# Will this change to a Trainium2 kernel pass its check?

The kernel runs 3 model parts in a row (beit, dsv2, gptneo) on the 8 cores of one Trainium2 chip. It is written with Tile and Bass and kept as a source tree under src/, which a build step joins into one file. The check builds it, runs it in the instruction-level simulator with the race detector on, and compares the outputs with a reference. The source before the change passes.

## The change

~~~diff
--- a/src/beit/stages.py
+++ b/src/beit/stages.py
@@ -45,10 +45,9 @@
     nc, tc, arena, c, s, t = k.nc, k.tc, k.arena, k.c, k.s, k.b
     done = {}
     with tc.tile_critical(name="beit_in", done=done):
-        nc.sync.wait_ge(s.pe, 1)
         sp = k.load(done, "dsv2.wqr", "dsv2.wqr")
         sp = stream.own(nc, s, done, dsv2_loads.own_tiles(k.d, k.ins, k.on_sp), k.d.wkvo, sp)
-        k.load(done, "beit.wo", "dsv2.grow", sp)
+        k.load(done, "beit.wo", "dsv2.lift", sp)
         warm(nc, arena, c, 5, 12)
         at = norm_in.run(nc, arena, c, t, s)
         done.update({(s.dve, at[2] - 1): [c.cols_a[:]], (s.dve, at[2]): [c.cols_b[:]]})
@@ -68,7 +67,7 @@
         with tc.tile_critical(name="beit_out", done=done):
             stream.behind(nc, t.mixr[:])
             k.load(done, "beit.wup", "beit.wdn")
-            warm(nc, arena, c, 6, 11)
+            warm(nc, arena, c, 6, 13)
             at = out_proj.project(nc, arena, c, t, s)
             warm(nc, arena, c, 6, 12)
             at = out_proj.norm(nc, arena, c, t, s, at)
--- a/src/common/order.py
+++ b/src/common/order.py
@@ -1,9 +1,9 @@
 ORDER = (
     "beit.x0", "beit.x1", "beit.x2", "beit.x3", "beit.wq", "beit.wk", "beit.wv", "beit.hank0", "beit.hank1",
-    "dsv2.wqr", "beit.wo", "beit.bor", "beit.lsr", "dsv2.cos", "dsv2.sin", "dsv2.grow",
+    "dsv2.wqr", "beit.wo", "beit.bor", "beit.lsr", "dsv2.cos", "dsv2.sin", "dsv2.grow", "dsv2.lift",
     "beit.wup", "beit.wdn",
     "dsv2.wg0",
-    "dsv2.lift", "gptneo.k0", "gptneo.k1", "dsv2.wo", "dsv2.wu0",
+    "gptneo.k0", "gptneo.k1", "dsv2.wo", "dsv2.wu0",
     "dsv2.wu4", "dsv2.wg2", "dsv2.wu2", "dsv2.wg1", "dsv2.wu1", "dsv2.sg1", "dsv2.su1", "dsv2.wd0", "dsv2.wd1", "dsv2.wd2", "dsv2.wd3",
     "gptneo.wk", "gptneo.wv",
     "gptneo.wq", "gptneo.v0", "gptneo.v1", "gptneo.wo",
--- a/src/dsv2/finish.py
+++ b/src/dsv2/finish.py
@@ -18,7 +18,7 @@
         nc.vector.wait_ge(*mark)
     return mark
 def add_up_on_pe(nc, arena, c, t, h, n, bank):
-    part, own, rows = {2: (t.yall2, t.y1n2, t.x2n[:, 2, 0:128]), 3: (t.yall3, t.y1n3, t.x2n[:, 2, 128:256])}[n]
+    part, own, rows = {1: (t.yall1, t.y1n1, t.x2n[:, 1, :]), 2: (t.yall2, t.y1n2, t.x2n[:, 2, 0:128]), 3: (t.yall3, t.y1n3, t.x2n[:, 2, 128:256])}[n]
     y = arena.bank(bank, part.shape[2])
     nc.vector.wait_ge(*h.mark("pe", accumulate(nc, y, ((c.eye[:], part[:, r, :]) for r in range(8)))))
     return h.mark("dve", nc.vector.tensor_tensor(own[:], y, rows, ALU.add))
--- a/src/dsv2/stages.py
+++ b/src/dsv2/stages.py
@@ -17,7 +17,7 @@
         done = {}
         with tc.tile_critical(name="dsv2_entry", done=done):
             nc.sync.wait_ge(s.pe, 3)
-            k.load(done, "dsv2.lift", "dsv2.wu0")
+            k.load(done, "gptneo.k0", "dsv2.wu0")
             warm(nc, arena, c, 1, 3)
             at = latents.norm(nc, arena, c, t, s)
             query.piece(nc, arena, t, 0)
@@ -43,20 +43,20 @@
                                  c.eye, c.ones, c.mask, *arena.banks])
         for n, (dst, src) in enumerate(zip((t.mix0, t.mix1, t.mix2, t.mix3), mix.sent(t))):
             gather(cc, n, dst[:], src[:])
-        gptneo.keys(k, 0)
+        for h in range(2):
+            gptneo.keys(k, h)
 def experts(k):
     nc, tc, arena, c, s, t = k.nc, k.tc, k.arena, k.c, k.s, k.d
     with tc.collective(replica_groups=EVERY, shared_outs=[x[:] for x in (*hidden.landed(t), t.ssall)], sems=5) as cc:
         done = {}
         with tc.tile_critical(name="dsv2_out", done=done):
-            warm(nc, arena, c, 3, 4)
+            warm(nc, arena, c, 3, 3)
             at = out_proj.run(nc, arena, c, t, s)
             done.update({(s.dve, 6): [t.xgs0[:]], (s.dve, 7): [t.xgs1[:]], (s.dve, 9): [t.xgs2[:]], (s.dve, 10): [t.xgs3[:]], (s.dve, 11): [t.x2T[:]]})
             settle(done, s, at, [t.wo, t.mix0, t.mix1, t.mix2, t.mix3, *landing(k), t.mine, t.resid, t.residg, c.cols_b, c.ones, c.eye,
                                  *[arena.banks[i] for i in (0, 1, 3, 4, 5)]])
         for n, (dst, src) in enumerate(zip(hidden.landed(t), out_proj.sent(t))):
             gather(cc, n, dst[:], src[:])
-        gptneo.keys(k, 1)
         done = {}
         with tc.tile_critical(name="dsv2_ss", done=done):
             at = out_proj.squares(nc, arena, c, t, s)
--- a/src/gptneo/stages.py
+++ b/src/gptneo/stages.py
@@ -31,20 +31,20 @@
         nc.vector.wait_ge(*of_q)
         nc.vector.wait_ge(*of_rst)
         of_qb = qkv.query(nc, arena, t, h)
-        summed1 = add_up(nc, d, h, d.yall1, 1)
         tile.fill(14)
         of_k, of_v = (qkv.project(nc, arena, t, h, s, name) for name in ("wk", "wv"))
         nc.vector.wait_ge(*of_k)
         of_prod = qkv.key(nc, arena, t, h)
         nc.vector.wait_ge(*of_v)
         of_vn = qkv.value(nc, arena, t, h)
+        summed1 = add_up_on_pe(nc, arena, c, d, h, 1, 0)
         k.tile = tile
-        for q in range(3):
+        for q in (1, 2):
             finish(done, tile.free[q], arena.banks[q])
         finish(done, tile.free[1], tile.sent(0))
         finish(done, tile.free[2], tile.sent(1))
-        finish(done, summed, d.yall0, d.y1n0, t.xb)
-        finish(done, summed1, d.yall1, d.y1n1, d.four, d.x2n)
+        finish(done, summed, d.yall0, d.y1n0, d.four, t.xb)
+        finish(done, summed1, d.yall1, d.y1n1, d.x2n, arena.banks[0])
         finish(done, of_rst, arena.banks[6])
         finish(done, of_qb, t.qb, t.qf, arena.banks[4])
         finish(done, of_prod, t.kn, t.prod, arena.banks[5])
~~~

## Review

The diff moves the load of dsv2.lift earlier, drops a wait on s.pe in beit_in, moves the second gptneo.keys, and sums yall1 on the PE into bank 0. It moves gptneo.keys from the experts collective to the one before. What do the lines of src/dsv2/stages.py show around both places?

~~~text
$ cat -n src/dsv2/stages.py | sed -n '1,80p'
1	from contextlib import contextmanager
2	from src.beit import stages as beit
3	from src.beit.finish import row_tiles as beit_rows
4	from src.common import stream
5	from src.common.counts import Counts, finish
6	from src.common.exchange import EVERY, gather, scatter
7	from src.common.sems import settle
8	from src.common.warm import warm
9	from src.dsv2 import attention as mix
10	from src.dsv2.start import landing
11	from src.dsv2.config import PARTS
12	from src.dsv2 import down as out_sums, experts as hidden, finish as total, latents, lift, out_proj, query
13	from src.gptneo import stages as gptneo
14	def attention(k):
15	    nc, tc, arena, c, s, t = k.nc, k.tc, k.arena, k.c, k.s, k.d
16	    with tc.collective(replica_groups=EVERY, shared_outs=[x[:] for x in (t.lat, t.mix0, t.mix1, t.mix2, t.mix3)], sems=5) as cc:
17	        done = {}
18	        with tc.tile_critical(name="dsv2_entry", done=done):
19	            nc.sync.wait_ge(s.pe, 3)
20	            k.load(done, "dsv2.lift", "dsv2.wu0")
21	            warm(nc, arena, c, 1, 3)
22	            at = latents.norm(nc, arena, c, t, s)
23	            query.piece(nc, arena, t, 0)
24	            query.piece(nc, arena, t, 1)
25	            at = latents.turn(nc, arena, c, t, s, at)
26	            done[(s.dve, at[2])] = [t.lsrc[:], arena.banks[0][:], arena.banks[7][:]]
27	            query.piece(nc, arena, t, 2)
28	            at = query.roots(nc, arena, c, t, s, at)
29	            done[(s.dve, at[2])] = [arena.banks[3][:]]
30	            at = query.last_piece(nc, arena, t, s, at)
31	            settle(done, s, at, [t.wqc, t.latn, t.ktmp, t.krot, t.kcs, t.small, *landing(k), t.rall, t.rq, t.qn, t.qr, t.qtab,
32	                                 c.eye, c.ones, c.ones32, c.cols_b, c.eps6, *[arena.banks[i] for i in (1, 2, 4, 5)]])
33	        gather(cc, 4, beit.flat(t.lat), t.lsrc[:].rearrange("p k c -> p (k c)"))
34	        beit.rows(k)
35	        done = {}
36	        with tc.tile_critical(name="dsv2_mix", done=done):
37	            warm(nc, arena, c, 1, 4)
38	            at = lift.run(nc, arena, c, t, s)
39	            at, left = mix.run(nc, arena, c, t, s, at)
40	            for n, x in enumerate(mix.sent(t)):
41	                finish(done, (s.act, left[n]), x)
42	            settle(done, s, at, [t.lat, t.latv, t.lift, t.kn, t.v, t.qn, t.qr, t.p, t.pt, t.small,
43	                                 c.eye, c.ones, c.mask, *arena.banks])
44	        for n, (dst, src) in enumerate(zip((t.mix0, t.mix1, t.mix2, t.mix3), mix.sent(t))):
45	            gather(cc, n, dst[:], src[:])
46	        gptneo.keys(k, 0)
47	def experts(k):
48	    nc, tc, arena, c, s, t = k.nc, k.tc, k.arena, k.c, k.s, k.d
49	    with tc.collective(replica_groups=EVERY, shared_outs=[x[:] for x in (*hidden.landed(t), t.ssall)], sems=5) as cc:
50	        done = {}
51	        with tc.tile_critical(name="dsv2_out", done=done):
52	            warm(nc, arena, c, 3, 4)
53	            at = out_proj.run(nc, arena, c, t, s)
54	            done.update({(s.dve, 6): [t.xgs0[:]], (s.dve, 7): [t.xgs1[:]], (s.dve, 9): [t.xgs2[:]], (s.dve, 10): [t.xgs3[:]], (s.dve, 11): [t.x2T[:]]})
55	            settle(done, s, at, [t.wo, t.mix0, t.mix1, t.mix2, t.mix3, *landing(k), t.mine, t.resid, t.residg, c.cols_b, c.ones, c.eye,
56	                                 *[arena.banks[i] for i in (0, 1, 3, 4, 5)]])
57	        for n, (dst, src) in enumerate(zip(hidden.landed(t), out_proj.sent(t))):
58	            gather(cc, n, dst[:], src[:])
59	        gptneo.keys(k, 1)
60	        done = {}
61	        with tc.tile_critical(name="dsv2_ss", done=done):
62	            at = out_proj.squares(nc, arena, c, t, s)
63	            done[(s.dve, 2)] = [t.x2T[:]]
64	            settle(done, s, at, [t.sq, t.ssrow, c.ones, c.eye, arena.banks[2], arena.banks[3]])
65	        gather(cc, 4, t.ssall[:], t.ssrow[:], "R p c -> S (R p) c")
66	    done = {}
67	    with tc.tile_critical(name="dsv2_x2rows", done=done):
68	        at = total.residual_rows(nc, arena, c, t, s)
69	        settle(done, s, at, [t.x2T, t.x2n, c.eye32, arena.banks[5], arena.banks[6]])
70	    done = {}
71	    with tc.tile_critical(name="dsv2_join", done=done):
72	        for n, x in enumerate(hidden.landed(t)):
73	            out = (t.xg0, t.xg1)[n % 2][:, :, PARTS[n // 2]]
74	            (nc.scalar.copy(out, x[:]) if n % 2 else nc.vector.tensor_copy(out, x[:])).then_inc((s.dve, s.act)[n % 2], 1)
75	        done.update({(s.dve, 1): [t.x0[:]], (s.act, 1): [t.x1[:]], (s.dve, 2): [t.x2[:], t.xg0[:]], (s.act, 2): [t.x3[:], t.xg1[:]]})
76	    done = {}
77	    with tc.tile_critical(name="dsv2_up", done=done):
78	        stream.behind(nc, t.x0[:])
79	        k.load(done, "dsv2.wu4", "gptneo.wv")
80	        warm(nc, arena, c, 7, 3)
~~~

The diff also changes the last stages. What do the lines of src/gptneo/stages.py show for keys, add_up, the banks and finish?

~~~text
$ cat -n src/gptneo/stages.py | sed -n '1,79p'
1	from src.common.counts import Counts, finish
2	from src.common.exchange import gather
3	from src.common.sems import settle
4	from src.dsv2.down import Rows
5	from src.dsv2.finish import add_up, add_up_on_pe
6	from src.gptneo import attention as mix
7	from src.gptneo import norm, out_proj, qkv, weights
8	def keys(k, h):
9	    nc, arena, c, s, t = k.nc, k.arena, k.c, k.s, k.g
10	    done = {}
11	    with k.tc.tile_critical(name=f"gptneo_keys{h}", done=done):
12	        at = weights.turn_keys(nc, arena, c, t, s, h)
13	        settle(done, s, at, [t.kp, c.eye, *[arena.banks[i] for i in weights.BANKS]])
14	def begin(k):
15	    nc, arena, c, s, t, d, h, done = k.nc, k.arena, k.c, k.s, k.g, k.d, Counts(k.s), {}
16	    with k.tc.tile_critical(name="gptneo_qkv", done=done):
17	        nc.scalar.preload_act_table_set("natural_log_exp_and_others")
18	        tile = Rows(nc, arena, d, h, 2)
19	        norm.bias(nc, c, t, h)
20	        of_x = norm.sum_up(nc, arena, c, t, d, h)
21	        tile.fill(3)
22	        total = norm.over_features(nc, arena, c, h, 5, t.xT, of_x)
23	        of_hg, of_sq = norm.centre(nc, arena, c, t, h, total)
24	        tile.fill(4)
25	        nc.tensor.wait_ge(*of_hg)
26	        of_q = qkv.project(nc, arena, t, h, s, "wq")
27	        var = norm.over_features(nc, arena, c, h, 6, t.sq, of_sq)
28	        of_rst = norm.root(nc, arena, c, t, h, var)
29	        out_proj.base(nc, c, t, h)
30	        summed = add_up(nc, d, h, d.yall0, 0)
31	        nc.vector.wait_ge(*of_q)
32	        nc.vector.wait_ge(*of_rst)
33	        of_qb = qkv.query(nc, arena, t, h)
34	        summed1 = add_up(nc, d, h, d.yall1, 1)
35	        tile.fill(14)
36	        of_k, of_v = (qkv.project(nc, arena, t, h, s, name) for name in ("wk", "wv"))
37	        nc.vector.wait_ge(*of_k)
38	        of_prod = qkv.key(nc, arena, t, h)
39	        nc.vector.wait_ge(*of_v)
40	        of_vn = qkv.value(nc, arena, t, h)
41	        k.tile = tile
42	        for q in range(3):
43	            finish(done, tile.free[q], arena.banks[q])
44	        finish(done, tile.free[1], tile.sent(0))
45	        finish(done, tile.free[2], tile.sent(1))
46	        finish(done, summed, d.yall0, d.y1n0, t.xb)
47	        finish(done, summed1, d.yall1, d.y1n1, d.four, d.x2n)
48	        finish(done, of_rst, arena.banks[6])
49	        finish(done, of_qb, t.qb, t.qf, arena.banks[4])
50	        finish(done, of_prod, t.kn, t.prod, arena.banks[5])
51	        finish(done, of_vn, t.vn, t.rst, arena.banks[7])
52	        settle(done, s, h.last(), [d.y16all, d.hid, d.wd, t.xT, t.cen, t.hg, t.sq, t.wq, t.wk, t.wv,
53	                                   c.eye, c.ones, c.cols_a, c.cols_b, c.eps5])
54	def attend(k):
55	    nc, arena, c, s, t, d, h, done = k.nc, k.arena, k.c, k.s, k.g, k.d, Counts(k.s), {}
56	    with k.tc.tile_critical(name="gptneo_mix", done=done):
57	        tile, tile.h = k.tile, h
58	        of_sc = mix.scores(nc, arena, c, t, h, lambda: tile.fill(1))
59	        of_p, of_diag = mix.softmax(nc, arena, c, t, h, of_sc)
60	        tile.fill(6)
61	        of_mix = mix.mix(nc, arena, c, t, h, s, of_p, of_diag)
62	        of_os = out_proj.share(nc, arena, t, h, s, of_mix)
63	        finish(done, add_up_on_pe(nc, arena, c, d, h, 2, 1), d.yall2, d.y1n2, arena.banks[1])
64	        finish(done, tile.free[3], tile.sent(1), arena.banks[3])
65	        finish(done, of_os, t.os)
66	        settle(done, s, h.last(), [t.qb, t.prod, t.kp, t.sT, t.small, t.pe, t.p, t.diag, t.pT, t.vp, t.vn, t.mix, t.wo, d.x2n, d.hid, d.wd,
67	                                   c.eye, c.eye32, c.ones32, *[arena.banks[i] for i in (4, 5, 6, 7)]])
68	def sent(k, cc):
69	    t = k.g
70	    gather(cc, 9, t.oall[:], t.os[:].rearrange("p t j -> p (t j)"))
71	def seed(k):
72	    out_proj.seed(k.nc, k.arena, k.c, k.g)
73	    return [k.g.xb, k.c.eye32, k.arena.banks[6], k.arena.banks[7]]
74	def output(k):
75	    arena, s, t, h, done = k.arena, k.s, k.g, Counts(k.s), {}
76	    with k.tc.tile_critical(name="gptneo_out", done=done):
77	        out_proj.run(k.nc, arena, k.c, t, h)
78	        settle(done, s, h.last(), [t.oall, t.o, k.c.eye, arena.banks[6], arena.banks[7]])
79	    k.nc.scalar.dma_start(k.outs[2][:, :].flatten().rearrange("(b p f) -> p b f", b=2, p=128), t.o[:])
~~~

begin builds Rows from src/dsv2/down.py. When is each bank of that tile written and read, and what does tile.free hold?

~~~text
$ cat -n src/dsv2/down.py | sed -n '1,43p'
1	import concourse.bass as bass
2	from concourse import mybir
3	from src.common.order import NUMBER
4	from src.common.pe import accumulate
5	from src.common.sems import RING
6	from src.dsv2.config import HID_TILES
7	ALU = mybir.AluOpType
8	def last_tokens(nc, arena, t, s, pid):
9	    out = arena.bank(4, 256)
10	    for part in ("wd0", "wd1", "wd2", "wd3"):
11	        load = NUMBER["dsv2." + part]
12	        nc.tensor.wait_ge(s.ring[load % RING], 16 * (load // RING + 1))
13	    for j in range(16):
14	        mm = accumulate(nc, out[:, j * 16:(j + 1) * 16],
15	                        ((t.wd[0:n, kk, j * 128:(j + 1) * 128], t.hid[0:n, kk, 368:384]) for kk, n in enumerate(HID_TILES)))
16	    mm.then_inc(s.pe, 1)
17	    nc.vector.wait_ge(s.pe, 1)
18	    nc.vector.tensor_copy(t.y16s[:], out.rearrange("p (j t) -> p j t", j=16)).then_inc(s.dve, 1)
19	    own = t.y16s[:, bass.ds(pid * 2, 2), :]
20	    nc.gpsimd.wait_ge(s.dve, 1)
21	    nc.gpsimd.tensor_tensor(own, own, t.x2T[:, :, 368:384], ALU.add).then_inc(s.pool, 1)
22	    return 1, 0, 1, 1
23	class Rows:
24	    def __init__(self, nc, arena, t, h, a):
25	        self.nc, self.arena, self.t, self.h, self.a = nc, arena, t, h, a
26	        self.todo = [(q, kk) for q in range(4) for kk in range(7)]
27	        self.free = []
28	    def fill(self, n=28):
29	        nc, t, h = self.nc, self.t, self.h
30	        for q, kk in self.todo[:n]:
31	            k, bank = HID_TILES[kk], self.arena.bank(q)
32	            mm = nc.tensor.matmul(bank, t.hid[0:k, kk, self.a * 128:(self.a + 1) * 128], self.features(t.wd[0:k, kk, :], q),
33	                                  start=kk == 0, stop=kk == 6)
34	            if kk == 6:
35	                nc.scalar.wait_ge(*h.mark("pe", mm))
36	                dst = self.features(self.sent()[:], q) if self.a < 2 else self.sent(q // 2)[:, :, q % 2 * 64:q % 2 * 64 + 64]
37	                self.free.append(h.mark("act", nc.scalar.copy(dst, bank if self.a < 2 else bank.rearrange("p (s c) -> p s c", s=8))))
38	        del self.todo[:n]
39	    def features(self, x, q):
40	        return x[:, q * 512:(q + 1) * 512] if self.a < 2 else x.rearrange("p (s n c) -> p n s c", s=8, n=4)[:, q, :, :]
41	    def sent(self, half=0):
42	        t = self.t
43	        return (t.ysrc0, t.ysrc1, (t.ysrc2, t.ysrc3)[half])[self.a]
~~~

The diff adds entry 1 to add_up_on_pe. What do add_up, add_up_on_pe and residual_rows of src/dsv2/finish.py wait on?

~~~text
$ cat -n src/dsv2/finish.py | sed -n '1,24p'
1	from concourse import mybir
2	from src.common.pe import accumulate, empty, turn
3	ALU = mybir.AluOpType
4	def residual_rows(nc, arena, c, t, s):
5	    blocks = [t.x2T[:, m, a * 128:(a + 1) * 128] for a in range(3) for m in range(2)]
6	    turn(nc, arena.bank(5), blocks[0:4], c.eye32).then_inc(s.pe, 1)
7	    turn(nc, arena.bank(6), blocks[4:6], c.eye32).then_inc(s.pe, 1)
8	    nc.vector.wait_ge(s.pe, 1)
9	    empty(nc, s, False, t.x2n[:, 0:2, :], arena.bank(5).rearrange("p (a c) -> p a c", a=2))
10	    nc.scalar.wait_ge(s.pe, 2)
11	    empty(nc, s, True, t.x2n[:, 2, :], arena.bank(6, 256))
12	    return 2, 1, 1, 0
13	def add_up(nc, t, h, part, a):
14	    four, own = t.four, (t.y1n0, t.y1n1, t.y1n2)[a]
15	    for out, x, y in ((four[:], part[:, 0:4, :], part[:, 4:8, :]), (four[:, 0:2, :], four[:, 0:2, :], four[:, 2:4, :]),
16	                      (four[:, 2, :], four[:, 0, :], t.x2n[:, a, :]), (own[:], four[:, 1, :], four[:, 2, :])):
17	        mark = h.mark("dve", nc.vector.tensor_tensor(out, x, y, ALU.add))
18	        nc.vector.wait_ge(*mark)
19	    return mark
20	def add_up_on_pe(nc, arena, c, t, h, n, bank):
21	    part, own, rows = {2: (t.yall2, t.y1n2, t.x2n[:, 2, 0:128]), 3: (t.yall3, t.y1n3, t.x2n[:, 2, 128:256])}[n]
22	    y = arena.bank(bank, part.shape[2])
23	    nc.vector.wait_ge(*h.mark("pe", accumulate(nc, y, ((c.eye[:], part[:, r, :]) for r in range(8)))))
24	    return h.mark("dve", nc.vector.tensor_tensor(own[:], y, rows, ALU.add))
~~~

In down.py the ACT copy of bank 0 waits for the seventh matmul, but a later PE write to bank 0 has no wait there. Does src/gptneo/norm.py make the PE wait for ACT after that copy?

~~~text
$ cat -n src/gptneo/norm.py | sed -n '1,28p'
1	from concourse import mybir
2	from src.common.consts import first_column
3	from src.common.pe import accumulate
4	ALU = mybir.AluOpType
5	ACT = mybir.ActivationFunctionType
6	def over_tokens(cols, name):
7	    at = first_column(name)
8	    return cols[:, at:at + 16].unsqueeze(2).broadcast_to([128, 16, 16])
9	def bias(nc, c, t, h):
10	    at = first_column("gptneo_b_a")
11	    return h.mark("dve", nc.vector.tensor_copy(t.hg[:, :, 16], c.cols_b[:, at:at + 16]))
12	def sum_up(nc, arena, c, t, d, h):
13	    x = arena.bank(4, 256)
14	    nc.vector.wait_ge(*h.mark("pe", accumulate(nc, x, ((c.eye[:], d.y16all[:, r, :]) for r in range(8)))))
15	    return h.mark("dve", nc.vector.tensor_copy(t.xT[:], x.rearrange("p (k t) -> p k t", k=16)))
16	def over_features(nc, arena, c, h, bank, x, ready):
17	    nc.tensor.wait_ge(*ready)
18	    return h.mark("pe", accumulate(nc, arena.bank(bank, 16), ((c.ones[:], x[:, k, :]) for k in range(16))))
19	def centre(nc, arena, c, t, h, total):
20	    nc.vector.wait_ge(*total)
21	    sums = arena.bank(5, 16).unsqueeze(1).broadcast_to([128, 16, 16])
22	    nc.vector.wait_ge(*h.mark("dve", nc.vector.scalar_tensor_tensor(t.cen[:], sums, -1.0 / 2048, t.xT[:], ALU.mult, ALU.add)))
23	    of_hg = h.mark("dve", nc.vector.tensor_tensor(t.hg[:, :, 0:16], t.cen[:], over_tokens(c.cols_b, "gptneo_g_a"), ALU.mult))
24	    return of_hg, h.mark("dve", nc.vector.tensor_tensor(t.sq[:], t.cen[:], t.cen[:], ALU.mult))
25	def root(nc, arena, c, t, h, var):
26	    nc.scalar.wait_ge(*var)
27	    nc.scalar.wait_ge(*h.mark("act", nc.scalar.activation(t.rst[:], arena.bank(6, 16), ACT.Ln, bias=c.eps5[:], scale=1.0 / 2048)))
28	    return h.mark("act", nc.scalar.activation(t.rst[:], t.rst[:], ACT.Exp, scale=-0.5))
~~~

The same bank 0 hazard depends on the projections that precede the new sum. What do the functions of src/gptneo/qkv.py wait for and mark?

~~~text
$ cat -n src/gptneo/qkv.py | sed -n '1,31p'
1	from concourse import mybir
2	from src.common.order import NUMBER
3	from src.common.pe import accumulate
4	from src.common.sems import RING
5	from src.gptneo.config import SCALE
6	ALU = mybir.AluOpType
7	BANKS = {"wq": 4, "wk": 5, "wv": 7}
8	def project(nc, arena, t, h, s, name):
9	    w, load = getattr(t, name), NUMBER["gptneo." + name]
10	    nc.tensor.wait_ge(s.ring[load % RING], 16 * (load // RING + 1))
11	    for n in range(2):
12	        mm = accumulate(nc, arena.bank(BANKS[name])[:, n * 17:n * 17 + 17], ((w[:, k, n * 128:(n + 1) * 128], t.hg[:, k, :]) for k in range(16)))
13	    return h.mark("pe", mm)
14	def parts(arena, t, name):
15	    x = arena.bank(BANKS[name], 34).rearrange("p (n t) -> p n t", n=2)
16	    return x[:, :, 0:16], x[:, :, 16:17].broadcast_to([128, 2, 16]), t.rst[:].unsqueeze(1).broadcast_to([128, 2, 16])
17	def pairs(x):
18	    return x[:].rearrange("p (n t) -> p n t", n=2)
19	def query(nc, arena, t, h):
20	    x, bias, rst = parts(arena, t, "wq")
21	    nc.vector.wait_ge(*h.mark("dve", nc.vector.scalar_tensor_tensor(pairs(t.qf), x, SCALE, rst, ALU.mult, ALU.mult)))
22	    return h.mark("dve", nc.vector.scalar_tensor_tensor(pairs(t.qb), bias, SCALE, pairs(t.qf), ALU.mult, ALU.add))
23	def rooted(nc, arena, t, h, name, out):
24	    x, bias, rst = parts(arena, t, name)
25	    nc.vector.wait_ge(*h.mark("dve", nc.vector.tensor_tensor(pairs(out), x, rst, ALU.mult)))
26	    return h.mark("dve", nc.vector.tensor_tensor(pairs(out), pairs(out), bias, ALU.add))
27	def key(nc, arena, t, h):
28	    nc.vector.wait_ge(*rooted(nc, arena, t, h, "wk", t.kn))
29	    return h.mark("dve", nc.vector.tensor_tensor(t.prod[:], t.kn[:], t.qb[:], ALU.mult))
30	def value(nc, arena, t, h):
31	    return rooted(nc, arena, t, h, "wv", t.vn)
~~~

The keys section moves too. How does src/gptneo/weights.py turn the keys, with which banks and waits?

~~~text
$ cat -n src/gptneo/weights.py | sed -n '1,15p'
1	from src.common.order import NUMBER
2	from src.common.pe import empty, turn
3	from src.common.sems import RING
4	BANKS = (6, 7)
5	def turn_keys(nc, arena, c, t, s, h):
6	    load = NUMBER[f"gptneo.k{h}"]
7	    nc.tensor.wait_ge(s.ring[load % RING], 16 * (load // RING + 1))
8	    for n in range(4):
9	        if n >= 2:
10	            nc.tensor.wait_ge(*((s.act, n - 1) if h else ((s.dve, s.act)[n % 2], n // 2)))
11	        tp = arena.bank16(BANKS[n % 2])
12	        turn(nc, tp, (t.kp[:, h, 4 * n + i, :] for i in range(4)), c.eye).then_inc(s.pe, 1)
13	        (nc.vector, nc.scalar)[n % 2 or h].wait_ge(s.pe, n + 1)
14	        empty(nc, s, n % 2 == 1 or h, t.kp[:, h, 4 * n:4 * n + 4, :], tp[:, 0:512].rearrange("p (b s) -> p b s", b=4))
15	    return (4, 4, 0, 0) if h else (4, 2, 2, 0)
~~~

weights.py shows keys waits by ring NUMBER with local counts up to 4, and gptneo norm and qkv give the PE no wait on ACT. Where do the docs treat critical sections and their semaphores?

~~~text
$ grep -rnE 'tile_critical|critical section|critical.*(clear|reset|semaphore)' docs
(library or docs, not printed)
~~~

The grep pointed, among other places, to the part on critical sections in docs/trainium-docs/programming-models/02-tile.md, from line 118 on. What are the rules for done sections and reused semaphores?

~~~text
$ cat -n docs/trainium-docs/programming-models/02-tile.md | sed -n '116,176p'
(library or docs, not printed)
~~~

The Tile page leaves it to the kernel to order a body's instructions against each other, and the values listed in done= count from the section's entry. Does accumulate in src/common/pe.py contain any wait before its first matmul?

~~~text
$ cat -n src/common/pe.py | sed -n '1,16p'
1	def accumulate(nc, out, terms):
2	    terms = list(terms)
3	    for i, (w, x) in enumerate(terms):
4	        mm = nc.tensor.matmul(out, w, x, start=i == 0, stop=i == len(terms) - 1)
5	    return mm
6	def turn(nc, out, blocks, eye):
7	    at = 0
8	    for block in blocks:
9	        rows = block.shape[0]
10	        last = nc.tensor.transpose(out[0:block.shape[1], at:at + rows], block, eye[0:rows, 0:rows])
11	        at += rows
12	    return last
13	def empty(nc, s, on_act, dst, src):
14	    if on_act:
15	        return nc.scalar.copy(dst, src).then_inc(s.act, 1)
16	    return nc.vector.tensor_copy(dst, src).then_inc(s.dve, 1)
~~~

On which engine does out_proj.base in src/gptneo/out_proj.py work, and does it make the PE wait?

~~~text
$ cat -n src/gptneo/out_proj.py | sed -n '1,33p'
1	from concourse import mybir
2	from src.common.consts import first_column
3	from src.common.order import NUMBER
4	from src.common.pe import accumulate
5	from src.common.sems import RING
6	ALU = mybir.AluOpType
7	def by_tile(x):
8	    return x[:].rearrange("p t j -> p j t")
9	def share(nc, arena, t, h, s, of_mix):
10	    out = arena.bank(5, 256)
11	    load = NUMBER["gptneo.wo"]
12	    nc.tensor.wait_ge(s.ring[load % RING], 16 * (load // RING + 1))
13	    nc.tensor.wait_ge(*of_mix)
14	    for j in range(16):
15	        mm = accumulate(nc, out[:, j:256:16], ((t.wo[:, n, j * 128:(j + 1) * 128], t.mix[:, n * 16:(n + 1) * 16]) for n in range(2)))
16	    nc.vector.wait_ge(*h.mark("pe", mm))
17	    return h.mark("dve", nc.vector.tensor_copy(t.os[:], out.rearrange("p (t j) -> p t j", t=16)))
18	def base(nc, c, t, h):
19	    b = first_column("gptneo_b_o")
20	    return h.mark("dve", nc.vector.tensor_tensor(by_tile(t.xb), t.xT[:], c.cols_a[:, b:b + 16].unsqueeze(2).broadcast_to([128, 16, 16]), ALU.add))
21	def blocks(arena):
22	    return arena.bank(6, 128), arena.bank(7, 128)
23	def seed(nc, arena, c, t):
24	    for b, out in enumerate(blocks(arena)):
25	        nc.tensor.matmul(out, t.xb[:, 8 * b:8 * b + 8, :].rearrange("p t j -> p (t j)"), c.eye32[:], start=True, stop=False)
26	def run(nc, arena, c, t, h):
27	    out = blocks(arena)
28	    for b in range(2):
29	        for r in range(8):
30	            mm = nc.tensor.matmul(out[b], t.oall[:, r, b * 128:(b + 1) * 128], c.eye[:], start=False, stop=r == 7)
31	        (nc.vector, nc.scalar)[b].wait_ge(*h.mark("pe", mm))
32	    h.mark("dve", nc.vector.tensor_copy(t.o[:, 0, :], out[0]))
33	    h.mark("act", nc.scalar.copy(t.o[:, 1, :], out[1]))
~~~

pe.py lines 1 to 5 have no wait, and out_proj.base runs on DVE. Bank 0 is therefore read by ACT and rewritten by the PE with no ordering wait in the lines read. Will the check report this as a race?

## Verdict

1. The change moves keys(1), and sums yall1 on the PE into bank 0.
2. keys(1) waits for ring of k1, loaded in dsv2_entry; its banks 6 and 7 are settled by dsv2_mix, and its counts are 4 and 4.
3. Bank 0, the main risk: fill(3) and fill(4) finish q = 0 (down.py lines 30 to 37), and ACT copies bank 0 to ysrc2.
4. Before the change nothing in begin wrote bank 0 again. Now accumulate (pe.py lines 1 to 5) starts there after project wv.
5. The PE waits after that copy's matmul are of_hg and of_sq from DVE (norm.py) and the wq, wk and wv rings (qkv.py line 10); none follows the ACT mark.
6. DVE waits for of_rst, later on ACT, but the PE does not wait for DVE afterwards before the new sum.
7. Tile adds no wait between instructions of a body (02-tile.md line 118). The PE write and the ACT read are unordered, though likely far apart in time.

Forecast: data race.

## The check

~~~text
tile_stack_beit_dsv2_gptneo.py: 47 modules, 1872 lines
E   concourse.bass_interp.WorkerRaceCondition: Worker process crashed during simulation: 2 (exit code 1), 4 (exit code 1), 5 (exit code 1), 6 (exit code 1), 7 (exit code 1)
E   Worker 2 raised bass_rust.PsumBankConflict: PSUM bank conflict (core 1): PE WRITE(bank0) and the earlier Activation READ(bank0) both use PSUM bank 0, partitions 0-31, and nothing orders them: the earlier instruction is Activation instruction #114 and engine PE is only synchronized with Activation instructions through #113. Two engines may not access one 2048-byte PSUM bank within the same 32-partition quadrant at the same time, reads included and whether or not their bytes overlap (here partitions 0-127 on Activation and 0-127 on PE): the bank is one single-ported RAM per partition and the hardware does not arbitrate. On trn2 the NEFF runs to completion and NRT reports TRAINIUM_NC_ERROR_TYPE_PSUM_COLLISION (NRT_EXEC_COMPLETED_WITH_ERR, code 1004), a colliding read can return corrupted data and a colliding Activation or DVE write is mostly dropped; measured for every pairing of a PE write, an Activation read or write and a DVE read or write in one block, clean across quadrants and across banks. Order the two with a semaphore wait, or put them on different banks. (neuron-cc's sched
E   Prior Instruction I-2579 : ACT TensorCopy wait:S[act]>=110 out=[dt.bfloat16@timed_kernel/dsv2.ysrc2_238_set:[[1024, 128], [128, 8], [1, 64]]] in=[dt.float32@bank0_set:[[512, 128], [1, 512]]]  update:S[act]++1 layer=timed_kernel
E   Current Instruction I-2743 :  PE Matmult wait:S[DMAHOSTGEN3_88]>=128 out=[dt.float32@bank0_set:[[512, 128], [1, 256]]] in=[dt.bfloat16@timed_kernel/dsv2.yall1_241_set:[[2048, 128], [1, 256]], dt.bfloat16@timed_kernel/const.eye_94_set:[[128, 128], [1, 128]]] start_tensor_calc=True stop_tensor_calc=False tile_size=(128, 128) tile_position=(0, 0)  layer=timed_kernel
E   Prior READ AP: PhysicalAccessPattern(ap=[[512, 128], [1, 512]], offset=0, dtype=dt.float32, dynamic_ap_info=None, memref='bank0', memsetref='bank0_set', shape_register=None, bass_ap=None)
E   Current WRITE AP: PhysicalAccessPattern(ap=[[512, 128], [1, 256]], offset=0, dtype=dt.float32, dynamic_ap_info=None, memref='bank0', memsetref='bank0_set', shape_register=None, bass_ap=None)
E   Prior Instruction Traceback:
E     File "test_sim_stack_beit_dsv2_gptneo.py", line 1161, in test_tile_stack_beit_dsv2_gptneo
E       _rtest()
E     File "test_sim_stack_beit_dsv2_gptneo.py", line 867, in test_tile_stack_beit_dsv2_gptneo
E       _ret = tile_stack_beit_dsv2_gptneo_kernel(tc, ins, outs)
E     File "src/main.py:6, in tile_stack_beit_dsv2_gptneo_kernel
E       schedule__run(tc, ins, outs)
E     File "src/schedule.py:41, in schedule__run
E       gptneo_stages__begin(k)
E     File "src/gptneo/stages.py:24, in gptneo_stages__begin
E       tile.fill(4)
E     File "src/dsv2/down.py:37, in fill
E       self.free.append(h.mark("act", nc.scalar.copy(dst, bank if self.a < 2 else bank.rearrange("p (s c) -> p s c", s=8))))
E   Current Instruction Traceback:
E     File "test_sim_stack_beit_dsv2_gptneo.py", line 1161, in test_tile_stack_beit_dsv2_gptneo
E       _rtest()
E     File "test_sim_stack_beit_dsv2_gptneo.py", line 867, in test_tile_stack_beit_dsv2_gptneo
E       _ret = tile_stack_beit_dsv2_gptneo_kernel(tc, ins, outs)
E     File "src/main.py:6, in tile_stack_beit_dsv2_gptneo_kernel
E       schedule__run(tc, ins, outs)
E     File "src/schedule.py:41, in schedule__run
E       gptneo_stages__begin(k)
E     File "src/gptneo/stages.py:40, in gptneo_stages__begin
E       summed1 = dsv2_finish__add_up_on_pe(nc, arena, c, d, h, 1, 0)
E     File "src/dsv2/finish.py:23, in dsv2_finish__add_up_on_pe
E       nc.vector.wait_ge(*h.mark("pe", common_pe__accumulate(nc, y, ((c.eye[:], part[:, r, :]) for r in range(8)))))
E     File "src/common/pe.py:4, in common_pe__accumulate
E       mm = nc.tensor.matmul(out, w, x, start=i == 0, stop=i == len(terms) - 1)
E   (The other workers' errors are in this exception's `raised`, and on stderr.)
1 failed
~~~

## Finding the cause

The check reports a PSUM bank 0 conflict between the ACT copy and the PE matmul of the new sum. Does a PE wait on tile.free[0], placed just before that sum, remove the conflict?

The message names ACT TensorCopy I-2579, which reads bank 0 into ysrc2 (down.py line 37, from tile.fill(4) at gptneo/stages.py line 24), and PE Matmult I-2743, which writes bank 0 (finish.py line 23, called from gptneo/stages.py line 40). It says that the PE is synchronized with ACT only through instruction 113, while the copy is 114. The seven matmuls of fill(3) and fill(4) complete q = 0, ACT copies the bank and marks tile.free[0], and the PE goes on through of_hg, of_sq and the weight rings, none of which follows that mark. The change set it off by replacing add_up(nc, d, h, d.yall1, 1) on DVE with add_up_on_pe(..., 1, 0), which reuses bank 0 in the same section.

~~~diff
--- a/src/gptneo/stages.py
+++ b/src/gptneo/stages.py
@@ -37,6 +37,7 @@
         of_prod = qkv.key(nc, arena, t, h)
         nc.vector.wait_ge(*of_v)
         of_vn = qkv.value(nc, arena, t, h)
+        nc.tensor.wait_ge(*tile.free[0])
         summed1 = add_up_on_pe(nc, arena, c, d, h, 1, 0)
         k.tile = tile
         for q in (1, 2):
~~~

The PE now waits for the ACT mark of the bank 0 copy before the yall1 sum, so the reported conflict should go. ACT reaches that mark without waiting for a later PE instruction in the lines read, so no deadlock is expected. The check likely passes.

~~~text
tile_stack_beit_dsv2_gptneo.py: 47 modules, 1873 lines
Relative error of output 0 in the simulator: 3.510e-03
Relative error of output 1 in the simulator: 5.922e-03
Relative error of output 2 in the simulator: 6.524e-03
1 passed
~~~

## Why

In src/gptneo/stages.py, tile.fill(4) completes the q = 0 product in PSUM bank 0, and src/dsv2/down.py line 37 has ACT copy that bank into dsv2.ysrc2. The change then summed dsv2.yall1 with add_up_on_pe into the same bank, within the same section. The PE had waited for DVE marks and weight rings, but not for the ACT mark tile.free[0]. The first run reported a PsumBankConflict, inside a WorkerRaceCondition, between ACT's copy and a matmul of that sum. With nc.tensor.wait_ge(*tile.free[0]) as the one added line, the next run passed, the other parts of the change still in place.

In these versions, the section gptneo_qkv failed where the PE rewrote bank 0 with no wait on ACT's copy of it, and held where the PE waited for that copy's mark or did not rewrite the bank after it.

Read before the verdict: src/dsv2/stages.py:1-80, src/gptneo/stages.py:1-79, src/dsv2/down.py:1-43, src/dsv2/finish.py:1-24, src/gptneo/norm.py:1-28, src/gptneo/qkv.py:1-31, src/gptneo/weights.py:1-15, docs/trainium-docs/programming-models/02-tile.md:116-176, src/common/pe.py:1-16, src/gptneo/out_proj.py:1-33.
